# Will this change to a Trainium2 kernel pass its check?

The kernel runs 4 model parts in a row (falcon, t5enc, olmo, t5dec) on the 8 cores of one Trainium2 chip. It is written with Tile and Bass and kept as a source tree under src/, which a build step joins into one file. The check builds it, runs it in the instruction-level simulator with the race detector on, and compares the outputs with a reference. The source before the change passes.

## The change

~~~diff
--- a/src/olmo/final.py
+++ b/src/olmo/final.py
@@ -27,7 +27,7 @@
     x = s.tile("x_next", [P, D], key="mix_all0")
     s.ex.land(x)
     tokens_to_all(s.ex, "x_next", x[:], src)
-    s.ex.arrive("x_next")
+    s.ex.arrive("x_next", hold=True)
     s.prog.next_x = NextX([x[:]])
 def store_x(s):
     store_rows(s.tc, [(s.prog.outs[2][0:P, :], s.prog.next_x.rows[0])])
--- a/src/olmo/plan.py
+++ b/src/olmo/plan.py
@@ -19,7 +19,7 @@
     tot=6, keys=(0, 4), queries=(1, 7), sc=((2, 3), (6, 0)), pt=((4, 1), (4, 5)), mx=((2, 3), (6, 7)),
     x2=((0, 1, 2, 3), (4, 5, 6, 7)), y=(4, 5), gu=range(8),
     dn=(((0,), (1,), (2,), (3,)), ((5,), (6,), (7, 2), (5, 3))),
-    oss=(6, 0), ft=(7, 6), fo=(5, 1),
+    oss=(0, 0), ft=(1, 6), fo=(4, 1),
 )
 def plan():
     fixed, at = {name: int(at * KB) for name, at in SBUF.items()}, 180 * KB
--- a/src/olmo/stages.py
+++ b/src/olmo/stages.py
@@ -40,7 +40,7 @@
     s.y_own = [s.tile(f"y_own{i}", [P, YW], F32) for i in range(NT)]
     s.part_all0 = s.tile("part_all0", [P, N_CORES, CW])
     s.part_all1 = [s.tile(f"part_all1_{n}", [P, 512], key="part_all1", plus=n * KB) for n in range(4)]
-    s.ex.open(9, [*s.mix_all, *s.y_all, *s.y_own, s.part_all0, *s.part_all1])
+    s.ex.open(14, [*s.mix_all, *s.y_all, *s.y_own, s.part_all0, *s.part_all1])
 def queries_keys_values(s, load):
     start(s)
     s.ssq_all = s.tile("ssq_all", [4 * N_CORES, P], F32)
@@ -157,7 +157,7 @@
     finish_hidden(s, range(14, KD))
     for i in range(NT):
         s.ex.broadcast("part0", s.y_own[i][:], s.ys[i][:], TOKENS, group="parts")
-def down_and_rows(s, fill, load):
+def down_and_rows(s, fill, share, load):
     s.nc.scalar.preload_act_table_set("natural_log_exp_and_others")
     s.late = s.tile("late", [P, 4, CW], F32)
     part = lambda i, n: s.tile(f"part{i}_{n}", [P, 512], key="part", plus=(4 * i + n) * KB)
@@ -176,23 +176,24 @@
     for n in range(2):
         down(s, 1, n)
         send_part(n, "part1")
+    square_rows(s, add_partials(s), 0)
+    own_sums(s, 0)
+    own_rows(s, 0)
     down(s, 1, 2)
     send_part(2, "part1")
     s.ex.arrive("part1")
+    rows0 = s.tile("rows0", [P, CW])
+    norm_and_add(s, 0, rows0[:])
+    rows_to_all(s, rows0[:])
     for c in range(2):
         down(s, 1, 3, c)
         send_part(3, "part13", slice(c * CW, (c + 1) * CW))
     s.ex.arrive("part13")
-    square_rows(s, add_partials(s), 0)
-    own_sums(s, 0)
-    own_rows(s, 0)
-    rows0 = s.tile("rows0", [P, CW])
-    norm_and_add(s, 0, rows0[:])
     own_sums(s, 1)
-    rows_to_all(s, rows0[:])
-    load(s.prog.next_x.rows)
+    own_rows(s, 1)
+    share()
+    load()
     store_x(s)
-    own_rows(s, 1)
     fill("rows")
     s.slots = s.mix_all[1][:].rearrange("p r h t -> p r (h t)")
     s.prog.late_landing = [s.mix_all[1]]
--- a/src/schedule.py
+++ b/src/schedule.py
@@ -18,7 +18,7 @@
     ("olmo", olmo.output_projection, ("t5dec", t5dec.fill), ("t5enc", t5enc.stores)),
     ("t5dec", t5dec.early),
     ("olmo", olmo.hidden),
-    ("olmo", olmo.down_and_rows, ("t5dec", t5dec.fill), ("t5dec", t5dec.early_behind)),
+    ("olmo", olmo.down_and_rows, ("t5dec", t5dec.fill), ("t5dec", t5dec.share), ("t5dec", t5dec.early_behind)),
     ("t5dec", t5dec.early_rest),
     ("t5dec", t5dec.self_attention, ("olmo", olmo.last_sums), ("olmo", olmo.last_norm), ("olmo", olmo.last_rows)),
     ("t5dec", t5dec.cross),
--- a/src/t5dec/memory.py
+++ b/src/t5dec/memory.py
@@ -13,7 +13,9 @@
     for part, ps in enumerate(banks):
         split_copy(st.nc, memT[:, block(part, 8), :], ps, 5)
 def share_tiles(st, tiles):
-    moves = [(f"mem{n}", st.t[f"memT{n}"][:], st.t[f"memT{OWN_TILES + n}"][:]) for n in tiles]
+    theirs = [st.tile(f"memT{OWN_TILES + n}", [P, KD, P]) for n in tiles]
+    st.ex.land(*theirs)
+    moves = [(f"mem{n}", st.t[f"memT{n}"][:], there[:]) for n, there in zip(tiles, theirs)]
     st.ex.send(to_sibling(moves), "shared", forget=True)
     for n in tiles:
         st.ex.arrive(f"mem{n}")
--- a/src/t5dec/plan.py
+++ b/src/t5dec/plan.py
@@ -35,8 +35,7 @@
 def first_loads(st):
     return row(st, "g_a", D) + square(st, "wq") + square(st, "wk") + square(st, "wv")
 def next_loads(st):
-    gains = row(st, "g_c", CW) + row(st, "g_m", CW)
-    return square(st, "wcv") + gains + square(st, "wo") + square(st, "wcq")
+    return square(st, "wcv") + row(st, "g_c", CW) + row(st, "g_m", CW) + square(st, "wo")
 def ffn(st, n):
     slots = lambda src: by_rows(st.ins[src])[:, 4 * n : 4 * n + 4, :]
     return [st.filled(f"{name}{n}", [P, 4, FL], slots(src)) for name, src in (("wg", "w_gate"), ("wu", "w_up"))]
--- a/src/t5dec/project.py
+++ b/src/t5dec/project.py
@@ -21,7 +21,7 @@
             out=u[:, m, :], in0=ps[m][:], scalar=gain[:, m : m + 1], in1=resg[:, m, :], op0=ALU.mult, op1=ALU.add
         )
         send(m, u)
-        nc.vector.tensor_tensor(out=xT[:, m, :], in0=ps[m][:], in1=res[:, m, :], op=ALU.add)
+        st.projected = nc.vector.tensor_tensor(out=xT[:, m, :], in0=ps[m][:], in1=res[:, m, :], op=ALU.add)
         nc.scalar.activation(out=sq[:, m, :], in_=xT[:, m, :], func=ACTF.Square)
     return xT, sq
 def square_row(st, name, sq):
--- a/src/t5dec/stages.py
+++ b/src/t5dec/stages.py
@@ -35,8 +35,10 @@
     units(st, UNITS_EARLY[wait], wait if wait in UNIT_BANKS else "tail")
 def early(st):
     st.stream.load(first_loads(st), desc=DESC)
-def early_behind(st, gate):
-    st.stream.load(next_loads(st), gate=gate, desc=DESC)
+def share(st):
+    share_tiles(st, range(OWN_TILES))
+def early_behind(st):
+    st.stream.load(next_loads(st), gate=[st.t[f"memT{n}"][:] for n in range(OWN_TILES, RT)], desc=DESC)
 def early_rest(st):
     st.stream.load(ffn(st, 0), desc=DESC)
 def open_block(st):
@@ -46,9 +48,8 @@
     st.rows1, st.rows2 = (st.tile(name, [N_CORES, T], F32) for name in ("rows1", "rows2"))
     st.hid_all = st.tile("hid_all", [P, KF, T])
     st.outg = st.tile("outg", [P, N_CORES, CW])
-    theirs = [st.tile(f"memT{n}", [P, KD, P]) for n in range(OWN_TILES, RT)]
     st.arriving = [st.mix1_all, st.u1_all, st.rows1, st.mix2_all, st.u2_all, st.rows2, st.hid_all]
-    st.ex.open(23, [*st.arriving, *theirs, st.outg, *st.prog.late_landing])
+    st.ex.open(18, [*st.arriving, st.outg, *st.prog.late_landing])
 def flat(t):
     return t[:].rearrange("p k t -> p (k t)")
 def part(t, n):
@@ -73,8 +74,6 @@
     st.ex.settle_all()
     open_block(st)
     st.ex.exchange("mix1", flat(st.mix1_all), flat(mix1), SPREAD, group="mix1")
-    share_tiles(st, range(OWN_TILES))
-    st.stream.load(square(st, "wco"), gate=[st.mix1_all[:]], desc=DESC)
     norm()
     units(st, UNITS_B)
     send()
@@ -86,11 +85,11 @@
     x0g = gained_residual(st, "x0g", x0, g_c)
     parts = [(slice(0, T), lambda k: st.mix1_all[:, k, :])]
     st.x1, sq1 = project_residual(st, "o", "wo", parts, x0, x0g, g_c, send_u1)
+    st.stream.load(square(st, "wcq") + square(st, "wco"), after=st.projected, desc=DESC)
     units(st, UNITS_C[0])
     st.ex.exchange("q1", st.rows1[:], square_row(st, "o", sq1)[:], ROWS)
     st.x1g = gained_residual(st, "x1g", st.x1, g_m)
     units(st, UNITS_C[1])
-    st.ex.settle("shared")
 def cross(st):
     rest = ffn(st, 1) + ffn(st, 2) + ffn(st, 3) + w_down(st, DOWN_AHEAD)
     st.stream.load(rest, gate=[st.u1_all[:], st.rows1[:]], desc=DESC)
~~~

## Review

The diff moves banks, shifts the shared-memory tiles out of open_block, and changes the counts of open from 9 to 14 and from 23 to 18. Which files make up src, so that the exchange code and the memory plan can be found?

~~~text
$ wc -l src/*
     1 src/NAME
   206 src/build.py
    49 src/common/arena.py
    16 src/common/attention.py
    15 src/common/config.py
    42 src/common/constants.py
   133 src/common/exchange.py
    24 src/common/gated.py
    41 src/common/handover.py
    33 src/common/norms.py
    27 src/common/order.py
    42 src/common/pe.py
   132 src/common/planner.py
    59 src/common/program.py
    41 src/common/routes.py
    58 src/common/stream.py
   121 src/falcon/attention.py
    20 src/falcon/config.py
    79 src/falcon/down.py
   109 src/falcon/ln1.py
    45 src/falcon/mlp.py
    76 src/falcon/oproj.py
    18 src/falcon/plan.py
   121 src/falcon/qkv.py
    65 src/falcon/stages.py
   132 src/falcon/start.py
    10 src/main.py
    60 src/olmo/attention.py
    19 src/olmo/config.py
    51 src/olmo/ffn.py
    40 src/olmo/final.py
    51 src/olmo/oproj.py
    63 src/olmo/plan.py
    48 src/olmo/qkv.py
    42 src/olmo/spreads.py
   207 src/olmo/stages.py
    34 src/schedule.py
    29 src/t5dec/config.py
   106 src/t5dec/cross.py
    34 src/t5dec/ffn.py
    55 src/t5dec/memory.py
    45 src/t5dec/plan.py
    41 src/t5dec/project.py
   111 src/t5dec/selfatt.py
   141 src/t5dec/stages.py
    41 src/t5enc/attention.py
    21 src/t5enc/config.py
    78 src/t5enc/ffn.py
    63 src/t5enc/oproj.py
    98 src/t5enc/plan.py
    63 src/t5enc/qkv.py
   167 src/t5enc/stages.py
  3423 total
~~~

The listing gave the file names; src/common/exchange.py with 133 lines is the likely home of open, land, arrive, settle and hold. How does that file count increments, and what do open and land do?

~~~text
$ cat -n src/common/exchange.py | sed -n '1,80p'
1	from contextlib import ExitStack
2	import concourse.bass as bass
3	from concourse import mybir
4	from src.common.config import CHIP, ENG, N_CORES
5	from src.common.routes import ARMS, address, mask_of, rank_of
6	BY_SENDER = dict(repeat="R p f -> S p R f")
7	ROWS = dict(repeat="R p f -> S (R p) f")
8	SPREAD = dict(repeat="R (i j) f -> S (R i) (j f)", sizes={"i": 16, "j": 8})
9	TOKENS = dict(rearrange="R (S t) c -> S (t R) c")
10	TOKENS_STACKED = dict(rearrange="R (S t) c -> S (R t) c")
11	TOKENS_BY_SENDER = dict(rearrange="R (S t) c -> S t R c")
12	OWN_SENDS = "own sends"
13	class Group:
14	    def __init__(self, slot):
15	        self.slot, self.due, self.sources = slot, dict.fromkeys(range(N_CORES), 0), {r: [] for r in range(N_CORES)}
16	class Exchange:
17	    def __init__(self, tc):
18	        self.tc, self.cc = tc, None
19	    def open(self, slots, landing, alternate=False):
20	        self.close()
21	        self.landing, self.block = [t[:] for t in landing], ExitStack()
22	        self.cc = self.block.enter_context(
23	            self.tc.collective(
24	                replica_groups=CHIP, sems=slots, shared_outs=self.landing, alternate_barrier_sems=alternate
25	            )
26	        )
27	        self.slots, self.owed, self.groups, self.sent = {}, {}, {}, {}
28	    def close(self):
29	        if self.cc is not None:
30	            assert len(self.slots) == len(self.cc.sems) and not self.owed, (len(self.slots), list(self.owed))
31	            self.block.close()
32	            self.cc = None
33	    def land(self, *tiles):
34	        self.landing.extend(t[:] for t in tiles)
35	    def slot(self, name):
36	        if name not in self.slots:
37	            assert len(self.slots) < len(self.cc.sems), f"{name}: the block has {len(self.slots)} semaphores"
38	            self.slots[name] = self.cc.sems[len(self.slots)]
39	        return self.slots[name]
40	    def _group(self, name):
41	        if name not in self.groups:
42	            self.groups[name] = Group(self.slot(("settled", name)))
43	        return self.groups[name]
44	    def _owe(self, name, rank, count, aps):
45	        counts, zones = self.owed.setdefault(name, (dict.fromkeys(range(N_CORES), 0), []))
46	        counts[rank] += count
47	        zones.extend(ap for ap in aps if not any(ap is one for one in zones))
48	    def broadcast(self, name, dst, src, pattern, group=None):
49	        one = group and self._group(group)
50	        count = self.cc.remote_dma_broadcast_einops(
51	            dst, src, remote_sem=self.slot(name), local_sem=one.slot if one else None, **pattern
52	        )
53	        trigger = self.cc.last_trigger.ins
54	        self.sent.setdefault(name, []).append(trigger)
55	        self.tc.add_to_no_dep_group(OWN_SENDS, trigger)
56	        for rank in range(N_CORES):
57	            self._owe(name, rank, count, [dst])
58	            if one:
59	                one.due[rank] += self.tc.nc.gpsimd.remote_dma_broadcast_local_sem_inc
60	                one.sources[rank].append(src)
61	    def send(self, plan, group=None, then=None, engines=(ENG.Pool,), forget=False):
62	        one, seen = group and self._group(group), set()
63	        steps = {rank: plan(rank) for rank in range(N_CORES)}
64	        for rank, sends in steps.items():
65	            for name, moves in sends:
66	                self.slot(name)
67	                for lanes, _, dsts in moves:
68	                    for to, dst in dsts:
69	                        self._owe(name, to, len(lanes), [dst])
70	        for arm in self.tc.SwitchCoreId(list(engines), n=ARMS):
71	            rank = rank_of(arm)
72	            for name, moves in steps[rank]:
73	                transfers, taken = [], 0
74	                for lanes, src, dsts in moves:
75	                    mask = mask_of(lanes)
76	                    assert not mask & taken, (name, rank, lanes)
77	                    taken |= mask
78	                    to = []
79	                    for core, dst in dsts:
80	                        rid, pnc = address(arm, core, mask)
~~~

In lines 19 to 60 of src/common/exchange.py open asks for a number of semaphores, close asserts that all of them were used, and land extends self.landing after the collective was entered. t5dec line 73 settles all before open_block. Hazards named: slot totals, landing registration, memT4-type tiles sharing bytes, banks ft, oss and fo. How do arrive, hold, settle and forget behave in lines 80 to 133?

~~~text
$ cat -n src/common/exchange.py | sed -n '80,133p'
80	                        rid, pnc = address(arm, core, mask)
81	                        to.append(bass.Dst(dst, rid=rid, pnc=pnc, write_sem=self.slot(name).sem))
82	                    transfers.append(bass.RemoteDMATransfer(dma_engine_mask=mask, srcs=[src], dsts=to))
83	                    if one and rank not in seen:
84	                        one.sources[rank].append(src)
85	                sent = self.cc.remote_dma_fused(transfers, local_sem=one.slot if one else None)
86	                if forget:
87	                    self.tc.declare_no_dep(sent.ins, group=OWN_SENDS, reason="no bytes in common with them")
88	                if one and rank not in seen:
89	                    one.due[rank] += taken.bit_count()
90	            seen.add(rank)
91	            if then:
92	                then(rank)
93	    def arrive(self, name, aps=None, hold=False):
94	        counts, zones = self.owed.pop(name)
95	        assert len(set(counts.values())) == 1, (name, counts)
96	        return self.cc.wait_inc(
97	            self.slot(name), counts[0], acquire=zones if aps is None else aps, block_collective=hold
98	        )
99	    def arrive_at(self, rank, name, aps):
100	        return self.cc.wait_inc(self.slot(name), self.owed[name][0][rank], acquire=aps)
101	    def forget_owed(self, names):
102	        for name in names:
103	            self.owed.pop(name, None)
104	    def exchange(self, name, dst, src, pattern, group=None):
105	        self.broadcast(name, dst, src, pattern, group)
106	        return self.arrive(name)
107	    def settle(self, name):
108	        group = self.groups[name]
109	        due, group.due = group.due, dict.fromkeys(range(N_CORES), 0)
110	        sources, group.sources = group.sources, {r: [] for r in range(N_CORES)}
111	        if len(set(due.values())) == 1:
112	            every = []
113	            for ap in (ap for r in range(N_CORES) for ap in sources[r]):
114	                if not any(ap is one for one in every):
115	                    every.append(ap)
116	            self._settled(group, due[0], every)
117	        elif any(due.values()):
118	            for arm in self.tc.SwitchCoreId([ENG.Pool], n=ARMS):
119	                self._settled(group, due[rank_of(arm)], sources[rank_of(arm)])
120	    def _settled(self, group, count, sources):
121	        if count:
122	            self.cc.wait_inc(group.slot, count, acquire_for_writing=sources, block_collective=True)
123	    def settle_all(self):
124	        for name in self.groups:
125	            self.settle(name)
126	    def forget(self, name, inst):
127	        for trigger in self.sent[name]:
128	            every = mybir.DependencyQuery.ANY_SYNC
129	            self.tc.declare_no_dep(inst.ins, trigger, query=every, reason="the arrivals cover this core's own block")
130	        return inst
131	    def forget_all(self, inst):
132	        self.tc.declare_no_dep(inst.ins, group=OWN_SENDS, reason="the arrivals cover this core's own block")
133	        return inst
~~~

Lines 93 to 125 showed that arrive passes hold as block_collective, settle waits on the group slot, and land in line 34 adds to the very list given as shared_outs in line 24. The new memory tiles land inside the olmo block. Where does the plan in src/t5dec/plan.py place memT tiles and what lies on the same bytes?

~~~text
$ cat -n src/t5dec/plan.py | sed -n '1,45p'
1	from src.common.arena import Plan
2	from src.common.config import CW, D, KB, KD, P
3	from src.common.stream import by_rows, one_row
4	from src.t5dec.config import FL, RT
5	SBUF = {
6	    **{f"mem{n}": (76, 80, 84, 112)[n] for n in range(4)}, "wck": 8, "kT": 52, "v": 96, "squares": 100,
7	    **{f"memT{n}": (164, 168, 172, 176, 148, 152, 156, 160)[n] for n in range(RT)},
8	    "wq": 64, "wk": 72, "wv": 80, "wcq": 88, "wcv": 104, "wo": 112, "wco": 120,
9	    "g_a_row": 16, "g_c_row": 180, "g_m_row": 180.5,
10	    "wg0": 0, "wu0": 20, "wg1": 25, "wu1": 132, "wg2": 64, "wu2": 69, "wg3": 74, "wu3": 79,
11	    **{f"wd{n}": at for n, at in enumerate((8, 10.5, 13, 5, 104, 106.5, 109, 15.5))},
12	    "cs_p0": 84, "cs_p1": 86, "cs_p2": 88, "cs_p3": 90, "cs_pT0": 92, "cs_pT1": 94, "cs_pT2": 114, "cs_pT3": 116,
13	    **{f"{name}{n}": 164 + 0.5 * (3 * n + i) for n in range(5) for i, name in enumerate(("gs", "gl", "us"))},
14	}
15	BANKS = dict(
16	    g_a=5, hT=(4, 5), qsT=2, rsb1=5, ksT=3, ss=(2, 3), vs=2, ss_r=4, ss_p=5, ss_m=4,
17	    mem=((0, 1), (7, 4), (0, 1), (7, 4)), xs=5, g_c=5, g_m=4, o=(2, 3), o_row=4,
18	    qc=(2, 3), rs2=4, cs=((4, 6), (2, 4)), cs_p=((1, 6), (1, 2)), cs_m=(7, 3), cs_x=(0, 6), co=(2, 4), co_row=5,
19	    x2n=(0, 1), ff=(2, 4, 5, 6, 7), ff_up=3, rs3=0, rsb3=1, down=(0, 1),
20	)
21	UNIT_BANKS = {"mix": (7, 6), "y": (6,), "tail": (4, 3), "own": (0, 1), "cross": (0,)}
22	COPIED_BY_DVE = ("tail", "cross")
23	def plan():
24	    fixed = {name: int(at * KB) for name, at in SBUF.items()}
25	    small = [(137, 148), (181, 204.875), (31, 52), (56, 64)]
26	    return Plan(fixed, [(int(lo * KB), int(hi * KB)) for lo, hi in small], BANKS)
27	def square(st, name):
28	    return [st.filled(name, [P, KD, CW], by_rows(st.ins[name[0] + "_" + name[1:]]))]
29	def row(st, name, width):
30	    return [st.filled(f"{name}_row", [1, width], one_row(st.ins[name]))]
31	def mem(st, n):
32	    return [st.filled(f"mem{n}", [P, D], st.ins["mem"][P * n : P * n + P, :])]
33	def source_loads(st):
34	    return [one for n in range(4) for one in mem(st, n)]
35	def first_loads(st):
36	    return row(st, "g_a", D) + square(st, "wq") + square(st, "wk") + square(st, "wv")
37	def next_loads(st):
38	    gains = row(st, "g_c", CW) + row(st, "g_m", CW)
39	    return square(st, "wcv") + gains + square(st, "wo") + square(st, "wcq")
40	def ffn(st, n):
41	    slots = lambda src: by_rows(st.ins[src])[:, 4 * n : 4 * n + 4, :]
42	    return [st.filled(f"{name}{n}", [P, 4, FL], slots(src)) for name, src in (("wg", "w_gate"), ("wu", "w_up"))]
43	def w_down(st, parts):
44	    src = by_rows(st.ins["w_down"])
45	    return [st.filled(f"wd{n}", [P, 5, CW], src[:, 5 * n : 5 * n + 5, :]) for n in parts]
~~~

Line 7 puts memT0 to memT3 at 164 to 180 KB and memT4 to memT7 at 148 to 164 KB. Which olmo tiles does src/olmo/plan.py place at 148 to 164 KB, and how are the banks oss, ft and fo laid out?

~~~text
$ cat -n src/olmo/plan.py | sed -n '1,63p'
1	from src.common.arena import X_AT, Plan
2	from src.common.config import CW, D, KB, KD, P, block
3	from src.common.stream import Load, by_blocks, one_row
4	from src.olmo.config import E, F, LOAD_DEPTH
5	SBUF = dict(
6	    xT=0,
7	    w_q0=32, w_q1=36, w_k0=40, w_k1=44, w_v0=48, w_v1=52, ang4=56, comb=57,
8	    prob0=32, prob1=33, qh0=35, kh0=35.5, qh1=36, kh1=36.5, wo=56,
9	    x2T=32, hT=40, part=44, yn0=44, yn1=48, late=56,
10	    w_gate=64, w_up=96,
11	    **{f"{name}{i}": 88 + 4 * i + n for i in range(2) for n, name in enumerate(("ca_q", "sa_q", "ca_k", "sa_k"))},
12	    rot_a=120, rot_b=121, qr0=122, qr1=123, kr0=124, kr1=125,
13	    mix_all1=132, part_all0=136,
14	    wd0=0, wd1=140, wd2=148, wd3=156,
15	)
16	LANDING = dict(y_all0=4160, y_all1=4160, y_own0=544, y_own1=544, ssq_all=512, part_all1=4 * KB)
17	BANKS = dict(
18	    xt=(4, 5, 6, 7), q=(0, 2), k=(1, 3), v=(4, 5), ang=3, gb=(1, 2), gm=7, st=6,
19	    tot=6, keys=(0, 4), queries=(1, 7), sc=((2, 3), (6, 0)), pt=((4, 1), (4, 5)), mx=((2, 3), (6, 7)),
20	    x2=((0, 1, 2, 3), (4, 5, 6, 7)), y=(4, 5), gu=range(8),
21	    dn=(((0,), (1,), (2,), (3,)), ((5,), (6,), (7, 2), (5, 3))),
22	    oss=(6, 0), ft=(7, 6), fo=(5, 1),
23	)
24	def plan():
25	    fixed, at = {name: int(at * KB) for name, at in SBUF.items()}, 180 * KB
26	    fixed["mix_all0"] = X_AT["t5dec"]
27	    for name, size in LANDING.items():
28	        fixed[name], at = at, at + size
29	    return Plan(fixed, [(16 * KB, 20 * KB), (at, 204 * KB + 896), (20 * KB, 31 * KB)], BANKS)
30	def first_loads(s):
31	    ins = s.ins
32	    s.grow, s.gm8, s.ang4 = s.tile("grow", [1, 3, CW]), s.tile("gm8", [8, CW]), s.tile("ang4", [64, 2, 4, 64])
33	    loads = [Load(s.grow, one_row(ins[m]), s.grow[:, j, :]) for j, m in enumerate(("g_qn", "g_kn", "g_a2"))]
34	    loads.append(Load(s.gm8, ins["g_m2"].rearrange("(b c) -> b c", b=8)))
35	    angles = lambda m: ins[m].rearrange("(a b) e -> a b e", b=4)
36	    loads += [Load(s.ang4, angles(m), s.ang4[:, j, :, :]) for j, m in enumerate(("cos", "sin"))]
37	    s.w = {}
38	    for m in ("w_q", "w_k", "w_v"):
39	        src = ins[m].rearrange("(h p k) n -> h p k n", p=P, k=8)
40	        for h in range(2):
41	            loads.append(s.filled(f"{m}{h}", [P, 8, CW], src[h]))
42	            s.w |= {(m, 8 * h + k): loads[-1].tile[:, k, :] for k in range(8)}
43	    s.stream.load(loads, depth=LOAD_DEPTH)
44	def wo_load(s):
45	    wo = s.filled("wo", [P, KD, CW], s.ins["w_o"].rearrange("(h e) n -> e h n", e=E))
46	    s.wo = wo.tile
47	    return [wo]
48	def gate_up_loads(s, cuts):
49	    loads = []
50	    views = [s.ins[m].rearrange("(r p i) n -> p r i n", p=P, i=2) for m in ("w_gate", "w_up")]
51	    for lo, hi in zip(cuts, cuts[1:]):
52	        for j, key in enumerate(("w_gate", "w_up")):
53	            name, src = f"w{'gu'[j]}{lo}", views[j][:, lo:hi, :, :]
54	            loads.append(s.filled(name, [P, hi - lo, 2, F], src, key=key, plus=lo * 4 * F))
55	            t = loads[-1].tile
56	            for r in range(lo, hi):
57	                s.wgu[j, r], s.wgu_tile[j, r] = t[:, r - lo, :, :], t
58	    return loads
59	def down_loads(s):
60	    src = by_blocks(s.ins["w_down"])
61	    loads = [s.filled(f"wd{q}", [P, 2, D], src[:, block(q, 2), :]) for q in range(4)]
62	    s.wd = [one.tile for one in loads]
63	    return loads
~~~

src/olmo/plan.py line 14 puts wd2 at 148 and wd3 at 156 KB, the range of memT4 to memT7, and line 22 gives ft=(7, 6), oss=(6, 0), fo=(5, 1). Hazard: the sibling's memory lands over wd2 and wd3 while down(s, 1, 3) still reads. What do add_partials and rows_to_all do in src/olmo/final.py?

~~~text
$ cat -n src/olmo/final.py | sed -n '1,40p'
1	from src.common.config import ALU, CW, D, F32, N_CORES, P
2	from src.common.handover import NextX, store_rows, to_rank0, tokens_to_all
3	from src.common.norms import inv_root_act, square_sums
4	from src.common.pe import accumulate
5	from src.olmo.config import EPS, TOK
6	def add_partials(s):
7	    ps = s.bank("fo", [P, CW], n=0)
8	    accumulate(s.nc, ps[:], ((s.const.ident[:], s.part_all0[:, r, :]) for r in range(N_CORES)))
9	    return ps[:]
10	def fold(s, ps, n):
11	    for b in (2 * n, 2 * n + 1):
12	        rows = s.part_all1[n][:, (b - 2 * n) * CW : (b - 2 * n + 1) * CW]
13	        accumulate(s.nc, ps[:], [(s.fold[:, 8 - b : 8 - b + P], rows)], start=b == 0, stop=b == 7)
14	def square_rows(s, y, i):
15	    st = s.fs[i] = s.tile(f"fs{i}", [P, 2], F32)
16	    square_sums(s.nc, s.tile("junk", [P, CW])[:], y, st[:, 0:1])
17	    s.nc.vector.tensor_tensor(out=s.late[:, 2 + i, :], in0=y, in1=s.gm[:], op=ALU.mult)
18	def norm_and_add(s, i, out):
19	    st, t = s.fs[i], s.late[:, 2 + i, :]
20	    total = s.bank("ft", [P, 1], n=i)
21	    accumulate(s.nc, total[:], [(s.blk[:], st[:, 0:1])])
22	    inv_root_act(s.nc, st[:, 1:2], total[:], 1.0 / D, EPS)
23	    s.nc.vector.scalar_tensor_tensor(
24	        out=out, in0=t, scalar=st[:, 1:2], in1=s.late[:, i, :], op0=ALU.mult, op1=ALU.add
25	    )
26	def rows_to_all(s, src):
27	    x = s.tile("x_next", [P, D], key="mix_all0")
28	    s.ex.land(x)
29	    tokens_to_all(s.ex, "x_next", x[:], src)
30	    s.ex.arrive("x_next")
31	    s.prog.next_x = NextX([x[:]])
32	def store_x(s):
33	    store_rows(s.tc, [(s.prog.outs[2][0:P, :], s.prog.next_x.rows[0])])
34	def rows_to_rank0(s, slots):
35	    def stores(ranks):
36	        at = P + ranks[0] * TOK
37	        out = s.prog.outs[2][at : at + len(ranks) * TOK, :].rearrange("(r t) (b c) -> (t b) r c", t=TOK, b=8)
38	        return [(out, slots[:, ranks[0] : ranks[-1] + 1, :])]
39	    sets = {None: range(0, 1), "rows_near": range(1, 4), "rows_far": range(4, 8)}
40	    to_rank0(s.ex, sets, [(slots[:, 0, :], lambda rank: slots[:, rank, :])], own=False, stores=stores)
~~~

src/olmo/final.py showed that rows_to_all lands x_next, sends and arrives; norm_and_add takes bank ft. The diff adds hold=True to the arrive of x_next, and exchange.py line 97 turns that into block_collective, while the arrive of part13 stays without it. Where does the library define block_collective and wait_inc?

~~~text
$ grep -rnE 'block_collective|def wait_inc|shared_outs|alternate_barrier_sems|acquire_for_writing' lib/concourse
(library or docs, not printed)
~~~

The grep pointed to lib/concourse/tile.py. Hazard: part13 is not held on Pool, so the share may precede the sibling's down(s, 1, 3). What do lines 680 to 759 of tile.py state on wait_inc?

~~~text
$ cat -n lib/concourse/tile.py | sed -n '680,759p'
(library or docs, not printed)
~~~

Line 745 on showed that a marker on one of the block's own semaphores (not a kept one) without block_collective executes nothing itself, and that a held wait keeps later sends of the same collective behind it. What decides which wd tile down(s, 1, 3) reads, and over which k does it run, in src/olmo/ffn.py?

~~~text
$ cat -n src/olmo/ffn.py | sed -n '24,51p'
24	    done |= {("mul", m + 1): [s.hT[m], s.gu[m]] for m in range(FT)}
25	    done["mul", FT] += sg
26	    silu = lambda m: nc.scalar.activation(sg[m % 2][:], s.gu[m][:, 0, :], ACTF.Silu)
27	    multiply = lambda m: nc.vector.tensor_tensor(out=s.hT[m][:], in0=s.gu[m][:, 1, :], in1=sg[m % 2][:], op=ALU.mult)
28	    products = lambda m: [_gate_up_one(s, m, k, j, slice(0, T), False) for k in ks for j in range(2)][-1]
29	    gated_section(s.relay, "hidden", done, FT, 2, products, silu, multiply, hold_gpsimd=1)
30	def down(s, i, n, part=None):
31	    halves = len(s.plan.banks["dn"][i][n])
32	    w = 512 // halves
33	    for c in range(halves) if part is None else (part,):
34	        ps = s.bank("dn", [P, w], n=(i, n, c))
35	        down_sum(s, ps, i, n * 512 + c * w, range(FT))
36	        down_copy(s, ps, i, n, c)
37	def down_sum(s, ps, i, lo, ks):
38	    weight = lambda k: s.wd[k // 2][:, k % 2, lo : lo + ps.shape[1]]
39	    pairs = ((s.hT[k][:, block(i)], weight(k)) for k in ks)
40	    accumulate(s.nc, ps[:], pairs, start=ks[0] == 0, stop=ks[-1] == FT - 1)
41	def down_copy(s, ps, i, n, c=0):
42	    w = ps.shape[1]
43	    copy = s.nc.vector.tensor_copy if (n + c) % 2 and i == 0 else s.nc.scalar.copy
44	    copy(s.part[i][n][:, c * w : (c + 1) * w], ps[:])
45	def down_late_last(s, i, ns):
46	    ps = {n: s.bank("dn", [P, 512], n=(i, n, 0)) for n in ns}
47	    for ks in (range(0, 4), range(4, 6), range(6, FT)):
48	        for n in ns:
49	            down_sum(s, ps[n], i, n * 512, ks)
50	            if ks[-1] == FT - 1:
51	                down_copy(s, ps[n], i, n)
~~~

Lines 30 to 40 of src/olmo/ffn.py show that down reads s.wd over all k of FT, so wd2 and wd3 until the last part of down(s, 1, 3). Which tiles does share_tiles send, and does it add any wait, in src/t5dec/memory.py?

~~~text
$ cat -n src/t5dec/memory.py | sed -n '1,55p'
1	from src.common.config import BF16, CW, KD, P, block
2	from src.common.order import run
3	from src.common.pe import split_copy, turn_slots
4	from src.common.routes import to_sibling
5	from src.t5dec.config import RT
6	from src.t5dec.plan import COPIED_BY_DVE
7	from src.t5dec.selfatt import gains, own_x_columns
8	OWN_TILES = RT // 2
9	def transpose_mem(st, n):
10	    memT = st.tile(f"memT{n}", [P, KD, P])
11	    banks = [st.bank("mem", [P, 8, P], BF16, n=(n, part)) for part in range(2)]
12	    turn_slots(st.nc, banks, st.t[f"mem{n}"][:], st.const.ident[:])
13	    for part, ps in enumerate(banks):
14	        split_copy(st.nc, memT[:, block(part, 8), :], ps, 5)
15	def share_tiles(st, tiles):
16	    moves = [(f"mem{n}", st.t[f"memT{n}"][:], st.t[f"memT{OWN_TILES + n}"][:]) for n in tiles]
17	    st.ex.send(to_sibling(moves), "shared", forget=True)
18	    for n in tiles:
19	        st.ex.arrive(f"mem{n}")
20	def mem_slot(st, j, k):
21	    return st.t[f"memT{j}"][:, k, :]
22	def k_unit(st, j):
23	    ps = st.unit_banks.next([P, 2, P], name=f"kps{j}")
24	    for part in range(2):
25	        for ct in range(2):
26	            st.project(
27	                lambda m: ps[:, m, :], lambda k, m: st.t["wck"][:, k, block(m)], lambda k: mem_slot(st, j, k), ms=[ct],
28	                ks=range(8 * part, 8 * part + 8), start=(part, ct) == (0, 0), stop=(part, ct) == (1, 1),
29	            )
30	    st.unit_copy(st.t["kT"][:, :, P * j : P * j + P], ps[:])
31	def v_unit(st, j, parts=(0, 1)):
32	    if 0 in parts:
33	        st.t[f"vps{j}"] = st.unit_banks.next([P, CW], name=f"vps{j}")
34	    ps = st.t[f"vps{j}"]
35	    slots = range(0 if 0 in parts else KD // 2, KD if 1 in parts else KD // 2)
36	    st.sum(ps[:], ((mem_slot(st, j, k), st.t["wcv"][:, k, :]) for k in slots), start=0 in parts, stop=1 in parts)
37	    if 1 in parts:
38	        st.unit_copy(st.t["v"][:, j, :], ps[:])
39	def units(st, order, banks="own"):
40	    st.unit_banks = st.banks_of[banks]
41	    st.unit_copy = st.nc.vector.tensor_copy if banks in COPIED_BY_DVE else st.nc.scalar.copy
42	    def small_gains(_):
43	        gains(st, "g_c", [P, 2], "o (q k) -> o k q")
44	        gains(st, "g_m", [P, 2], "o (q k) -> o k q")
45	    run(order, {
46	        "T": lambda j: transpose_mem(st, j),
47	        "K": lambda j: k_unit(st, j),
48	        "V": lambda j: v_unit(st, j),
49	        "v": lambda j: v_unit(st, j, (0,)),
50	        "w": lambda j: v_unit(st, j, (1,)),
51	        "*": lambda n: st.keep_warm(n, st.unit_banks.order[0]),
52	        "A": lambda _: gains(st, "g_a", [P, KD], "o (p k) -> o k p"),
53	        "X": lambda _: own_x_columns(st),
54	        "G": small_gains,
55	    })
~~~

Lines 15 to 19 show that share_tiles sends memT tiles to the sibling and then places markers that lack hold. It matters whether PE may run down(s, 1, 3) before the norm matmul that feeds x_next. What do lines 1 to 59 of src/common/program.py set up about order?

~~~text
$ cat -n src/common/program.py | sed -n '1,59p'
1	from contextlib import contextmanager
2	from src.common.arena import Arena, Banks, size_of
3	from src.common.config import BF16, F32, P
4	from src.common.constants import Constants
5	from src.common.exchange import Exchange
6	from src.common.order import Relay
7	from src.common.pe import keep_warm
8	from src.common.stream import Load, Stream
9	class Program:
10	    def __init__(self, tc, ins, outs, sbuf, psum):
11	        self.tc, self.nc, self.ins, self.outs = tc, tc.nc, ins, outs
12	        self.arena = Arena(sbuf, psum)
13	        self.stream, self.exchange, self.relay = Stream(tc), Exchange(tc), Relay(tc)
14	        self.const = Constants(tc.nc, self.arena)
15	        self.next_x = None
16	        self._pids = {}
17	    def pid(self, engine):
18	        if engine.engine not in self._pids:
19	            self._pids[engine.engine] = engine.partition_id()
20	        return self._pids[engine.engine]
21	@contextmanager
22	def program(tc, ins, outs):
23	    with (
24	        tc.sbuf_pool(name="arena", bufs=1) as sbuf,
25	        tc.psum_pool(name="banks", bufs=1) as psum,
26	        tc.manual_schedule(),
27	    ):
28	        prog = Program(tc, ins, outs, sbuf, psum)
29	        yield prog
30	        prog.exchange.close()
31	class Layer:
32	    def __init__(self, prog, name, plan):
33	        self.prog, self.name, self.plan = prog, name, plan
34	        self.tc, self.nc, self.const = prog.tc, prog.nc, prog.const
35	        self.stream, self.ex, self.relay = prog.stream, prog.exchange, prog.relay
36	        self.ins = {k[len(name) + 1 :]: v for k, v in prog.ins.items() if k.startswith(name + "_")}
37	        self.t = {}
38	    def tile(self, name, shape, dtype=BF16, **how):
39	        self.t[name] = self.prog.arena.tile(self.plan, name, shape, dtype, **how)
40	        return self.t[name]
41	    def tiles(self, name, count, shape, dtype=BF16, **how):
42	        return [self.tile(f"{name}{n}", shape, dtype, **how) for n in range(count)]
43	    def filled(self, name, shape, src, out=None, **how):
44	        tile = self.tile(name, shape, **how)
45	        return Load(tile, src, out and out(tile))
46	    def filled_parts(self, name, count, shape, src, key=None):
47	        place = lambda n: {} if key is None else dict(key=key, plus=n * size_of(shape, BF16))
48	        return [self.filled(f"{name}{n}", shape, src(n), **place(n)) for n in range(count)]
49	    def bank(self, name, shape, dtype=F32, n=()):
50	        index = self.plan.banks[name]
51	        self.plan.asked.add(("bank", name))
52	        for one in (n,) if isinstance(n, int) else n:
53	            index = index[one]
54	        return self.prog.arena.bank(f"{name}_b{index}", index, shape, dtype)
55	    def banks(self, order):
56	        return Banks(self.prog.arena, order)
57	    def keep_warm(self, n, bank):
58	        ps = self.prog.arena.bank(f"warm_b{bank}", bank, [P, 512])
59	        keep_warm(self.nc, n, ps[:], self.const.zeros)
~~~

Line 26 opens tc.manual_schedule() without engines and spans the whole kernel, so each engine keeps the written order: PE runs the ft matmul before down(s, 1, 3) and x_next does not depend on the latter. The target core of the share remains. Which rank does to_sibling in src/common/routes.py address, and do other lines in src hold Pool on an arrival?

~~~text
$ grep -rnE 'def to_sibling|def sibling|sibling|rank \^|hold=True|block_collective' src
src/common/routes.py:29:    return lambda rank: [(name, [(engines, part(0), [(rank ^ i, part(i)) for i in (1, 2, 3)])])]
src/common/routes.py:31:    return lambda rank: [(name, [(engines, src, [(rank ^ i, dst)])])]
src/common/routes.py:34:        here = [(rank ^ i, place(i)) for i in range(4)]
src/common/routes.py:37:        moves += [(engines, src(1 - rank // 4), [(rank ^ i, place(i)) for i in at]) for engines, at in far]
src/common/routes.py:40:def to_sibling(moves):
src/common/routes.py:41:    return lambda rank: [(name, [(ALL_ENGINES, src, [(rank ^ 1, dst)])]) for name, src, dst in moves]
src/common/exchange.py:97:            self.slot(name), counts[0], acquire=zones if aps is None else aps, block_collective=hold
src/common/exchange.py:122:            self.cc.wait_inc(group.slot, count, acquire_for_writing=sources, block_collective=True)
src/t5dec/memory.py:4:from src.common.routes import to_sibling
src/t5dec/memory.py:17:    st.ex.send(to_sibling(moves), "shared", forget=True)
src/t5enc/stages.py:127:        "H": lambda i: e.ex.arrive(f"mix{i}", hold=True),
src/t5enc/stages.py:159:            e.ex.arrive(f"xy{NT - 1}", hold=True)
src/t5enc/ffn.py:77:        e.ex.arrive(f"rows{i}", hold=True)
~~~

The grep showed that to_sibling addresses rank ^ 1, and that holds on Pool stand in exchange.py line 122 and three t5enc lines before the change, none in src/olmo. The share therefore follows the held x_next but no wait for part13. Does the check report an unordered access between the sibling's memory tiles and the wd2 and wd3 reads?

## Verdict

1. The change sends memT0-3 to rank ^ 1 (routes.py 41) inside down_and_rows, landing as memT4-7 at 148-164 KB (t5dec/plan.py 7). Those bytes are wd2 at 148 and wd3 at 156 (olmo/plan.py 14).
2. Before, open_block named these tiles in shared_outs. Now land extends the list after the entry.
3. The new guard is the held arrive of x_next: Pool waits for every rank's x_next before later sends of this collective (tile.py 746-749).
4. Main risk: rows_to_all now precedes down(s, 1, 3). manual_schedule (program.py 26) keeps PE order, so x_next needs the ft matmul but no matmul of down(s, 1, 3), which reads wd0-wd3 (ffn.py 37-40). part13 would prove that the sibling is done, but its arrive has no hold and executes nothing on Pool. The sibling's matmuls on wd2 and wd3 are thus unordered with the landing: it fires.
5. Slots: shared and mem0-mem3 move, 9+5=14 and 23-5=18: closed. settle_all at stages.py 73 covers shared: closed.
6. Banks oss, ft, fo: their waits were not read, open.

Forecast: data race.

## The check

~~~text
tile_stack_falcon_t5_olmo_t5dec_b.py: 50 modules, 3269 lines
E   concourse.bass_interp.WorkerRaceCondition: Worker process crashed during simulation: 1 (exit code 1), 3 (exit code 1), 4 (exit code 1), 5 (exit code 1), 6 (exit code 1), 7 (exit code 1)
E   Worker 1 raised bass_rust.RaceCondition: Multi-core race on memT4_20503: prior op issued by core 0, current op issued by core 1 (detected on core 0)
E   WRITE(memT4_20503) without proper synchronization with prior op READ(wd2_19872) which is core 0 PE instruction #10367, but this WRITE is only synchronized with core 0 PE instructions through #10357.
E   Prior Instruction I-20478 :  PE Matmult out=[dt.float32@dn_b5_20473_set:[[256, 128], [1, 256]]] in=[dt.bfloat16@wd2_19872_set+1536:[[4096, 128], [1, 256]], dt.bfloat16@hT4_20249_set+128:[[256, 128], [1, 128]]] start_tensor_calc=False stop_tensor_calc=False tile_size=(128, 128) tile_position=(0, 0) ldweights=False  layer=timed_kernel/olmo_stages__down_and_rows
E   Current Instruction I-20528 :  PL RemoteDMAHostgenTriggerAnt wait:S[monotonic_255]>=R[Pool_monotonic_255_cnt] out=[dt.bfloat16@memT4_20503_set:[[2048, 128], [1, 2048]]] in=[dt.bfloat16@memT0_19240_set:[[2048, 128], [1, 2048]]] local_sem_update=SyncUpdate(sync_type='semaphore', id=134, ant_name='collective_9_88', update_mode='sem-add-imm', update_value=16, update_reg=None) dma_engine_masks=[65535] alu_ops=[0] n_srcs=[1] n_dsts=[1] dst_core_ids=[4] dst_routing_ids=[0] dst_write_sems=[135] dst_write_sem_names=['collective_10_88'] src_core_ids=[256] src_read_sems=[256] src_read_sem_names=['']  layer=timed_kernel/olmo_stages__down_and_rows
E   Prior READ AP: PhysicalAccessPattern(ap=[[4096, 128], [1, 256]], offset=1536, dtype=dt.bfloat16, dynamic_ap_info=None, memref='wd2_19872', memsetref='wd2_19872_set', shape_register=None, bass_ap=None)
E   Current WRITE AP: PhysicalAccessPattern(ap=[[2048, 128], [1, 2048]], offset=0, dtype=dt.bfloat16, dynamic_ap_info=None, memref='memT4_20503', memsetref='memT4_20503_set', shape_register=None, bass_ap=None)
E   Shadow view of prior READ:1526
E   Shadow view of current WRITE:2809
E   Prior Instruction Traceback:
E     File "test_sim_stack_falcon_t5_olmo_t5dec_b.py", line 1161, in test_tile_stack_falcon_t5_olmo_t5dec_b
E       _rtest()
E     File "test_sim_stack_falcon_t5_olmo_t5dec_b.py", line 867, in test_tile_stack_falcon_t5_olmo_t5dec_b
E       _ret = tile_stack_falcon_t5_olmo_t5dec_b_kernel(tc, ins, outs)
E     File "src/main.py:10, in tile_stack_falcon_t5_olmo_t5dec_b_kernel
E       schedule__run_layers(tc, ins, outs)
E     File "src/schedule.py:32, in schedule__run_layers
E       stage(layers[name], *(schedule__partial(work, layers[guest]) for guest, work in guests))
E     File "src/olmo/stages.py:189, in olmo_stages__down_and_rows
E       olmo_ffn__down(s, 1, 3, c)
E     File "src/olmo/ffn.py:35, in olmo_ffn__down
E       olmo_ffn__down_sum(s, ps, i, n * 512 + c * w, range(olmo_config__FT))
E     File "src/olmo/ffn.py:40, in olmo_ffn__down_sum
E       common_pe__accumulate(s.nc, ps[:], pairs, start=ks[0] == 0, stop=ks[-1] == olmo_config__FT - 1)
E     File "src/common/pe.py:5, in common_pe__accumulate
E       last = nc.tensor.matmul(
E   Current Instruction Traceback:
E     File "test_sim_stack_falcon_t5_olmo_t5dec_b.py", line 1161, in test_tile_stack_falcon_t5_olmo_t5dec_b
E       _rtest()
E     File "test_sim_stack_falcon_t5_olmo_t5dec_b.py", line 867, in test_tile_stack_falcon_t5_olmo_t5dec_b
E       _ret = tile_stack_falcon_t5_olmo_t5dec_b_kernel(tc, ins, outs)
E     File "src/main.py:10, in tile_stack_falcon_t5_olmo_t5dec_b_kernel
E       schedule__run_layers(tc, ins, outs)
E     File "src/schedule.py:32, in schedule__run_layers
E       stage(layers[name], *(schedule__partial(work, layers[guest]) for guest, work in guests))
E     File "src/olmo/stages.py:194, in olmo_stages__down_and_rows
E       share()
E     File "src/t5dec/stages.py:39, in t5dec_stages__share
E       t5dec_memory__share_tiles(st, range(t5dec_memory__OWN_TILES))
E     File "src/t5dec/memory.py:19, in t5dec_memory__share_tiles
...
E       send = self.tc.nc.gpsimd.remote_dma_fused(
E     File "concourse/bass.py", line 778, in checked
E   (The other workers' errors are in this exception's `raised`, and on stderr.)
1 failed
~~~

## Finding the cause

The output answered yes: core 1's write of memT4 is not ordered with core 0's PE read of wd2 in down(s, 1, 3, c). Workers 3 to 7 crashed as well. Do all messages in check.log name wd2 or wd3 against memT4 to memT7, or do other tiles race too?

~~~text
$ grep -rnE 'Worker [0-9]+ raised|WRITE\(|SemaphoreRace|Multi-core race' check.log
35:bass_rust.RaceCondition: Multi-core race on memT4_20503: prior op issued by core 6, current op issued by core 7 (detected on core 6)
105:bass_rust.RaceCondition: Multi-core race on memT4_20503: prior op issued by core 0, current op issued by core 1 (detected on core 0)
175:bass_rust.RaceCondition: Multi-core race on memT4_20503: prior op issued by core 3, current op issued by core 2 (detected on core 3)
245:bass_rust.RaceCondition: Multi-core race on memT4_20503: prior op issued by core 5, current op issued by core 4 (detected on core 5)
315:bass_rust.RaceCondition: Multi-core race on memT4_20503: prior op issued by core 2, current op issued by core 3 (detected on core 2)
385:bass_rust.RaceCondition: Multi-core race on memT4_20503: prior op issued by core 4, current op issued by core 5 (detected on core 4)
454:E   Worker 1 raised bass_rust.RaceCondition: Multi-core race on memT4_20503: prior op issued by core 0, current op issued by core 1 (detected on core 0)
455:E   WRITE(memT4_20503) without proper synchronization with prior op READ(wd2_19872) which is core 0 PE instruction #10367, but this WRITE is only synchronized with core 0 PE instructions through #10357.
~~~

All six race messages listed by the check.log grep name memT4 and a pair of cores n and n ^ 1. The one WRITE line listed, of worker 1, names the wd2 read at PE instruction 10367, with order through 10357; no other tile appears in those lines. Does a Pool wait for part13 ahead of the share order the landing behind the sibling's reads?

The message pairs core 1's send into memT4 on core 0 with core 0's matmul of down(s, 1, 3, c), which reads wd2 at 148 KB, the same bytes. The sender is ordered with core 0's PE through instruction 10357, and the read is 10367. The change puts share() into down_and_rows and rows_to_all ahead of down(s, 1, 3, c), so the held arrive of x_next in final.py proves the steps before that matmul alone. The part13 sends follow the last copies of down(s, 1, 3, c), but s.ex.arrive("part13") has no hold, so its marker executes no Pool wait and the share is issued without the sibling's part13. The trigger is the share moved behind a hold on the wrong arrival.

~~~diff
--- a/src/olmo/stages.py
+++ b/src/olmo/stages.py
@@ -188,7 +188,7 @@
     for c in range(2):
         down(s, 1, 3, c)
         send_part(3, "part13", slice(c * CW, (c + 1) * CW))
-    s.ex.arrive("part13")
+    s.ex.arrive("part13", hold=True)
     own_sums(s, 1)
     own_rows(s, 1)
     share()
~~~

The check likely passes: Pool waits for both part13 pieces of every rank before the share, and each piece follows the sender's copies out of down(s, 1, 3, c), hence its reads of wd2 and wd3. All ranks issue part13 before this wait, so no cycle is expected.

~~~text
tile_stack_falcon_t5_olmo_t5dec_b.py: 50 modules, 3269 lines
Relative error of output 0 in the simulator: 4.741e-03
Relative error of output 1 in the simulator: 6.352e-03
Relative error of output 2 in the simulator: 7.200e-03
Relative error of output 3 in the simulator: 8.164e-03
1 passed
~~~

## Why

The changed down_and_rows calls share(), sending memT0 to memT3 to rank ^ 1, into memT4 to memT7 at 148 to 164 KB, the bytes of wd2 and wd3. The held arrive of x_next stood ahead of this send, but rows_to_all precedes down(s, 1, 3, c), and part13's arrive had no hold. The check reported RaceCondition: core 1's write of memT4 against core 0's PE read of wd2, #10367, with order only through #10357. With hold=True on part13's arrive as the only further edit the check passed; whether the x_next hold is still needed is not isolated.

Here the landing failed behind a held wait for a message sent before the peer's last reads of those bytes; it held behind one whose last message followed them and, before the change, in a collective opened after down_and_rows.

Read before the verdict: src/common/exchange.py:1-80, src/common/exchange.py:80-133, src/t5dec/plan.py:1-45, src/olmo/plan.py:1-63, src/olmo/final.py:1-40, lib/concourse/tile.py:680-759, src/olmo/ffn.py:24-51, src/t5dec/memory.py:1-55, src/common/program.py:1-59.
